# Will this change to a Trainium2 kernel pass its check?

The kernel runs 3 model parts in a row (nomic, lumina, bloom560) on the 8 cores of one Trainium2 chip. It is written with Tile and Bass and kept as a source tree under src/, which a build step joins into one file. The check builds it, runs it in the instruction-level simulator with the race detector on, and compares the outputs with a reference. The source before the change passes.

## The change

~~~diff
--- a/src/common/attention.py
+++ b/src/common/attention.py
@@ -6,11 +6,11 @@
 from src.common.sems import Ring, Slot
 SCALE = 0.125
 MAXROWS = slice(64, 66)
-LAG, RESUME = 2, 4
+LAG, RESUME = 2, 5
 def constants(KT, QT, V):
     return [(KT[64:128, :, :], 0.0), (QT[64:128, :, :], 0.0), (V[:, :, :, 64:128], 1.0), (KT[MAXROWS, :, :], -1.0)]
 class Attention:
-    def __init__(self, core, region, sums_region, queries, unit, keys, rows_on_dve):
+    def __init__(self, core, region, sums_region, queries, unit, keys, rows_on_dve, keep):
         self.core, self.queries, self.unit, self.keys = core, queries, unit, keys
         self.tiles, self.per_head = keys // 128, queries // unit
         self.width = keys // (2 * -(-keys // (2 * BANK)))
@@ -23,7 +23,9 @@
         self.scaled, self.moved = [], core.pe.mark()
         self.probs = Ring(Slot(region.take(f"att_p{i}", [128, unit], BF16)) for i in range(7))
         self.sums = Slot(sums_region.take("att_sums", [64, unit], F32))
-        self.kept = Slot(sums_region.take("att_kept", [128, unit], F32))
+        self.keep = keep
+        if keep:
+            self.kept = Slot(sums_region.take("att_kept", [128, unit], F32))
     def bind(self, KT, QT, KA, QA, V, dest, wide, narrow, product):
         self.KT, self.QT, self.KA, self.QA, self.V, self.dest = KT, QT, KA, QA, V, dest
         self.wide, self.narrow, self.product = wide, narrow, product
@@ -99,7 +101,8 @@
         later = {}
         for u in range(units):
             for kt in range(n):
-                step = kt + LAG if u == 0 else max(kt + LAG, RESUME + kt // 2)
+                resume = RESUME - 1 if self.keep else RESUME if self.beside[u] else RESUME + 1
+                step = kt + LAG if u == 0 else max(kt + LAG, resume + kt // 2)
                 later.setdefault(u * n + step, []).append((u, kt))
         for u in range(units):
             self.rows_ready.wait(self.core.nc.tensor)
@@ -110,8 +113,12 @@
                 self._scores(u, kt, exps)
                 for pu, pkt in later.get(u * n + kt, []):
                     self._product(pu, pkt, exps)
-                if u and kt in (1, 2, 3):
-                    (self._keep, self._invert, self._scale)[kt - 1](u - 1)
+                if u and kt == 1:
+                    self._keep(u - 1)
+                if u and kt == (2 if self.keep else 1):
+                    self._invert(u - 1)
+                if u and kt == (3 if self.keep else 2):
+                    self._scale(u - 1)
                 for f in at.get(kt, []):
                     f()
                 if u + 1 < units and kt == n - 1:
@@ -119,10 +126,10 @@
         for step in range(units * n, units * n + n):
             for pu, pkt in later.get(step, []):
                 self._product(pu, pkt, exps)
-        self.kept, self.copied = Slot(self.product.view[:, 0:self.unit]), self.multiplied
+        self.keep = False
+        self._keep(units - 1)
         self._invert(units - 1)
         self._scale(units - 1)
-        self.product.give(self.scaled[-1])
         return self.core.dve.mark()
     def _scores(self, u, kt, exps):
         core = self.core
@@ -148,6 +155,9 @@
         self.multiplied = done
     def _keep(self, u):
         v = self.core.nc.vector
+        if not self.keep:
+            self.kept, self.copied = Slot(self.product.view[:, 0:self.unit]), self.multiplied
+            return
         self.kept.take(v)
         self.multiplied.wait(v)
         self.copied = self.core.dve.by(v.tensor_copy(self.kept.view[:, :], self.product.view[:, 0:self.unit]))
@@ -164,5 +174,7 @@
         mark = core.dve.by(v.tensor_mul(self.dest(h, slice(w * j, w * (j + 1))), self.kept.view[0:64, :], self.sums.view[:, :]))
         self.kept.give(mark)
         self.sums.give(mark)
+        if not self.keep:
+            self.product.give(mark)
         self.scaled.append(mark)
 
--- a/src/lumina/attention.py
+++ b/src/lumina/attention.py
@@ -7,7 +7,7 @@
     return after[0]
 def bound(core):
     t = core.t
-    att = Attention(core, t["l_att_at"], t["l_att_at"], T, UNIT, T, rows_on_dve=False)
+    att = Attention(core, t["l_att_at"], t["l_att_at"], T, UNIT, T, rows_on_dve=False, keep=False)
     def dest(h, cols):
         return t["l_mixA"][64 * h:64 * (h + 1), cols] if h < 2 else t["l_mixB"][:, cols]
     att.bind(t["l_KT"], t["l_QT"], t["l_KA"], t["l_QA"], t["l_V"], dest, core.banks.wide(0, 2), core.banks.ring(4, 5, 6), core.banks.slot[7])
--- a/src/nomic/attention.py
+++ b/src/nomic/attention.py
@@ -9,7 +9,7 @@
     return mark
 def bound(core):
     t = core.t
-    att = Attention(core, t["n_att_at"], t["n_sums_at"], OWN, UNIT, T, rows_on_dve=True)
+    att = Attention(core, t["n_att_at"], t["n_sums_at"], OWN, UNIT, T, rows_on_dve=True, keep=True)
     def dest(h, cols):
         return t["n_mixA"][64 * h:64 * (h + 1), cols] if h < 2 else t["n_mixB"][:, cols]
     att.bind(t["n_KT"], t["n_QT"], t["n_KA"], t["n_QA"], t["n_V"], dest, core.banks.wide(0, 2), core.banks.ring(4, 5, 6), core.banks.slot[7])
~~~

## Review

The diff makes the copy of the PSUM product into att_kept optional and moves the calls of _invert and _scale. This look, taken from the hunks of src/common/attention.py, asks how the unpatched file sets product, kept and probs.

~~~text
$ cat -n src/common/attention.py | sed -n '1,80p'
1	from functools import partial
2	from concourse import mybir
3	from src.common.banks import BANK
4	from src.common.core import BF16, F32
5	from src.common.mm import accumulate
6	from src.common.sems import Ring, Slot
7	SCALE = 0.125
8	MAXROWS = slice(64, 66)
9	LAG, RESUME = 2, 4
10	def constants(KT, QT, V):
11	    return [(KT[64:128, :, :], 0.0), (QT[64:128, :, :], 0.0), (V[:, :, :, 64:128], 1.0), (KT[MAXROWS, :, :], -1.0)]
12	class Attention:
13	    def __init__(self, core, region, sums_region, queries, unit, keys, rows_on_dve):
14	        self.core, self.queries, self.unit, self.keys = core, queries, unit, keys
15	        self.tiles, self.per_head = keys // 128, queries // unit
16	        self.width = keys // (2 * -(-keys // (2 * BANK)))
17	        self.parts = keys // (2 * self.width)
18	        self.rows_on_dve = rows_on_dve
19	        qt = queries // 128
20	        self.part = region.take("att_part", [128, qt, 2 * self.parts, 3], F32)
21	        self.top = region.take("att_top", [128, qt, 3], F32)
22	        self.split = region.take("att_split", [128, qt, 2], BF16)
23	        self.scaled, self.moved = [], core.pe.mark()
24	        self.probs = Ring(Slot(region.take(f"att_p{i}", [128, unit], BF16)) for i in range(7))
25	        self.sums = Slot(sums_region.take("att_sums", [64, unit], F32))
26	        self.kept = Slot(sums_region.take("att_kept", [128, unit], F32))
27	    def bind(self, KT, QT, KA, QA, V, dest, wide, narrow, product):
28	        self.KT, self.QT, self.KA, self.QA, self.V, self.dest = KT, QT, KA, QA, V, dest
29	        self.wide, self.narrow, self.product = wide, narrow, product
30	    def _tiles(self, j):
31	        return range(-(-j * self.unit // 128), -(-(j + 1) * self.unit // 128))
32	    def _pair(self, q, p):
33	        at = p * self.width
34	        rows = (slice(0, 64), slice(64, 128))
35	        self._maxima([(self.QA[r, 128 * q:128 * (q + 1)], self.KA[r, at:at + self.width]) for r in rows], self.part[:, q, p, 0:2], "X")
36	    def _single(self, q, p):
37	        keys = [slice((2 * p + b) * self.width, (2 * p + b + 1) * self.width) for b in range(2)]
38	        self._maxima([(self.QT[:, 2, 128 * q:128 * (q + 1)], self.KT[:, 2, k]) for k in keys], self.part[:, q, p, 2:3], "XY")
39	    def _maxima(self, operands, out, axes):
40	        core, v = self.core, self.core.nc.vector
41	        slot = self.wide.next()
42	        pair = slot.take(core.nc.tensor)
43	        for b, (lhsT, rhs) in enumerate(operands):
44	            inst = accumulate(core, pair[:, b, 0:self.width], [(lhsT, rhs)])
45	        core.pe.by(inst).wait(v)
46	        slot.give(core.dve.by(v.tensor_reduce(out, pair[:, :, 0:self.width], getattr(mybir.AxisListType, axes), mybir.AluOpType.max)))
47	    def _split(self, u):
48	        core, v, (h, j) = self.core, self.core.nc.vector, self.units[u]
49	        span = slice(self._tiles(j)[0], self._tiles(j)[-1] + 1)
50	        parts = self.parts * (2 if h < 2 else 1)
51	        core.dve.mark().wait(v)
52	        self.moved.wait(v)
53	        top = self.part[:, span, 0, h]
54	        if parts > 1:
55	            top = self.top[:, span, h]
56	            core.dve.by(v.tensor_reduce(top, self.part[:, span, 0:parts, h], mybir.AxisListType.X, mybir.AluOpType.max)).wait(v)
57	        core.dve.by(v.tensor_copy(self.split[:, span, 0], top)).wait(v)
58	        self.ready = core.dve.by(v.tensor_sub(self.split[:, span, 1], top, self.split[:, span, 0]))
59	    def _move(self, u):
60	        core, v, pe, (h, j) = self.core, self.core.nc.vector, self.core.nc.tensor, self.units[u]
61	        first, last = self._tiles(j)[0], self._tiles(j)[-1] + 1
62	        slot = self.wide.next()
63	        pair = slot.take(pe)
64	        self.ready.wait(pe)
65	        for q in range(first, last):
66	            at = 128 * (q - first)
67	            inst = core.nc.tensor.matmul(pair[0:2, 0, at:at + 128], lhsT=self.split[:, q, :], rhs=core.c["ident"],
68	                                         start=True, stop=True)
69	        done = self.moved = core.pe.by(inst)
70	        out, in_ = self.QT[MAXROWS, h, 128 * first:128 * last], pair[0:2, 0, 0:128 * (last - first)]
71	        if self.rows_on_dve:
72	            done.wait(v)
73	            mark = core.dve.by(v.tensor_copy(out, in_))
74	        else:
75	            mark = core.on_act(out, in_, "Copy", (done,))
76	        slot.give(mark)
77	        self.rows_ready = mark
78	    def _plan(self, order, extra):
79	        a, b = order
80	        units = [(2, a), (2, b)] + [(h, j) for j in order for h in range(2)]
~~~

The diff also changes the step at which products resume. This look, from the later hunks of src/common/attention.py, asks which waits and gives stand in the run loop, _scores, _product, _keep and _invert before the change.

~~~text
$ cat -n src/common/attention.py | sed -n '81,160p'
81	        pairs = {j: [partial(self._pair, q, p) for q in self._tiles(j) for p in range(2 * self.parts)] for j in order}
82	        singles = {j: [partial(self._single, q, p) for q in self._tiles(j) for p in range(self.parts)] for j in order}
83	        some, half = len(pairs[a]) // 4, len(pairs[b]) // 2
84	        split = [partial(self._split, u) for u in range(6)]
85	        return units, singles[a], [[*singles[b], split[1], *pairs[a][:some]], [*pairs[a][some:], split[2]], [split[3], *pairs[b][:half]],
86	                                   [*pairs[b][half:], split[4]], [split[5], *extra[::2]], list(extra[1::2])]
87	    def begin(self, order, extra=()):
88	        self.units, maxima, self.beside = self._plan(order, extra)
89	        for f in maxima:
90	            f()
91	            self.core.warm(self.product, 1, self.unit // 512 * 256 + 256)
92	    def open(self):
93	        self._split(0)
94	        self.core.warm(self.product, 2)
95	        self._move(0)
96	    def run(self):
97	        units = len(self.units)
98	        exps, n = {}, self.tiles
99	        later = {}
100	        for u in range(units):
101	            for kt in range(n):
102	                step = kt + LAG if u == 0 else max(kt + LAG, RESUME + kt // 2)
103	                later.setdefault(u * n + step, []).append((u, kt))
104	        for u in range(units):
105	            self.rows_ready.wait(self.core.nc.tensor)
106	            at = {}
107	            for i, job in enumerate(self.beside[u]):
108	                at.setdefault(i * n // len(self.beside[u]), []).append(job)
109	            for kt in range(n):
110	                self._scores(u, kt, exps)
111	                for pu, pkt in later.get(u * n + kt, []):
112	                    self._product(pu, pkt, exps)
113	                if u and kt in (1, 2, 3):
114	                    (self._keep, self._invert, self._scale)[kt - 1](u - 1)
115	                for f in at.get(kt, []):
116	                    f()
117	                if u + 1 < units and kt == n - 1:
118	                    self._move(u + 1)
119	        for step in range(units * n, units * n + n):
120	            for pu, pkt in later.get(step, []):
121	                self._product(pu, pkt, exps)
122	        self.kept, self.copied = Slot(self.product.view[:, 0:self.unit]), self.multiplied
123	        self._invert(units - 1)
124	        self._scale(units - 1)
125	        self.product.give(self.scaled[-1])
126	        return self.core.dve.mark()
127	    def _scores(self, u, kt, exps):
128	        core = self.core
129	        h, j = self.units[u]
130	        slot = self.narrow.next()
131	        ps = slot.take(core.nc.tensor)[:, 0:self.unit]
132	        done = core.pe.by(accumulate(core, ps, [(self.KT[:, h, 128 * kt:128 * (kt + 1)], self.QT[:, h, self.unit * j:self.unit * (j + 1)])]))
133	        p = self.probs.next()
134	        p.take(core.nc.scalar)
135	        mark = core.on_act(p.view[:, :], ps, "Exp", (done,), scale=SCALE)
136	        slot.give(mark)
137	        exps[u, kt] = (p, mark)
138	    def _product(self, u, kt, exps):
139	        core, h = self.core, self.units[u][0]
140	        p, mark = exps.pop((u, kt))
141	        if kt == 0:
142	            self.product.take(core.nc.tensor)
143	        mark.wait(core.nc.tensor)
144	        ps = self.product.view[:, 0:self.unit]
145	        inst = core.nc.tensor.matmul(ps, lhsT=self.V[:, kt, h, :], rhs=p.view[:, :], start=kt == 0, stop=kt == self.tiles - 1)
146	        done = core.pe.by(inst)
147	        p.give(done)
148	        self.multiplied = done
149	    def _keep(self, u):
150	        v = self.core.nc.vector
151	        self.kept.take(v)
152	        self.multiplied.wait(v)
153	        self.copied = self.core.dve.by(v.tensor_copy(self.kept.view[:, :], self.product.view[:, 0:self.unit]))
154	        self.product.give(self.copied)
155	    def _invert(self, u):
156	        core = self.core
157	        self.sums.take(core.nc.scalar)
158	        ln = core.on_act(self.sums.view[:, :], self.kept.view[64:128, :], "Ln", (self.copied,))
159	        self.inverse = core.on_act(self.sums.view[:, :], self.sums.view[:, :], "Exp", (ln,), scale=-1.0)
160	    def _scale(self, u):
~~~

Lines 138-154 show the product bank's guard is product.take at kt 0 against product.give after the copy. Hazards: an early product overwriting unread sums; wrong multiplied used; probs ring of 7 waiting on later PE products; a mark already superseded; region offsets shrinking without att_kept. This look, from the import on line 6, asks what Slot.take, give and Ring.next do.

~~~text
$ cat -n src/common/sems.py | sed -n '1,60p'
1	class Mark:
2	    def __init__(self, count, n):
3	        self.count, self.n = count, n
4	    def wait(self, eng):
5	        self.count.wait(eng, self.n)
6	class Count:
7	    def __init__(self, tc, name):
8	        self.sem, self.n, self.passed = tc.alloc_semaphore(name), 0, {}
9	    def by(self, inst, step=1):
10	        inst.then_inc(self.sem, step)
11	        self.n += step
12	        return Mark(self, self.n)
13	    def mark(self):
14	        return Mark(self, self.n)
15	    def wait(self, eng, n):
16	        key = str(eng.engine)
17	        if n > self.passed.get(key, 0):
18	            eng.wait_ge(self.sem, n)
19	            self.passed[key] = n
20	class Slot:
21	    def __init__(self, view):
22	        self.view, self.owed = view, []
23	    def take(self, *engs):
24	        for mark in self.owed:
25	            for eng in engs:
26	                mark.wait(eng)
27	        return self.view
28	    def give(self, *marks):
29	        self.owed = list(marks)
30	class Ring:
31	    def __init__(self, slots):
32	        self.slots, self.turn = list(slots), 0
33	    def next(self):
34	        slot = self.slots[self.turn % len(self.slots)]
35	        self.turn += 1
36	        return slot
~~~

The hunks drop att_kept from a region in lumina and keep it in nomic, so the bytes after it may move. This look, from the names in src/lumina/attention.py and src/nomic/attention.py, asks where l_att_at, n_att_at, n_sums_at and the kept and warm names are set or used.

~~~text
$ grep -rnE 'l_att_at|n_att_at|n_sums_at|att_kept|att_sums|def warm|\.warm\(|banks\.slot|\.kept|\.begin\(|\.open\(\)|\.run\(\)' src
src/schedule.py:39:        nomic.begin(core, region)
src/common/core.py:31:    def warm(self, bank, n, columns=512):
src/common/attention.py:25:        self.sums = Slot(sums_region.take("att_sums", [64, unit], F32))
src/common/attention.py:26:        self.kept = Slot(sums_region.take("att_kept", [128, unit], F32))
src/common/attention.py:91:            self.core.warm(self.product, 1, self.unit // 512 * 256 + 256)
src/common/attention.py:94:        self.core.warm(self.product, 2)
src/common/attention.py:122:        self.kept, self.copied = Slot(self.product.view[:, 0:self.unit]), self.multiplied
src/common/attention.py:151:        self.kept.take(v)
src/common/attention.py:153:        self.copied = self.core.dve.by(v.tensor_copy(self.kept.view[:, :], self.product.view[:, 0:self.unit]))
src/common/attention.py:158:        ln = core.on_act(self.sums.view[:, :], self.kept.view[64:128, :], "Ln", (self.copied,))
src/common/attention.py:164:        mark = core.dve.by(v.tensor_mul(self.dest(h, slice(w * j, w * (j + 1))), self.kept.view[0:64, :], self.sums.view[:, :]))
src/common/attention.py:165:        self.kept.give(mark)
src/nomic/flow.py:36:    core.warm(core.banks.slot[4], 8)
src/nomic/flow.py:66:    att.begin((0, 1), [lambda: l_prep.spread(core)])
src/nomic/flow.py:67:    att.open()
src/nomic/flow.py:69:    att.run()
src/nomic/flow.py:72:    core.warm(core.banks.slot[7], 6)
src/nomic/flow.py:73:    core.params.turn(core.banks.slot[4])
src/nomic/flow.py:96:    own = l_hand.turn(core, core.banks.slot[4], xn)
src/nomic/plan.py:15:    core.t["n_att_at"] = s
src/nomic/plan.py:43:    core.t["n_sums_at"] = Region(core, k.at, P, (N_QKV, N_ATT))
src/nomic/finish.py:14:        core.banks.slot[2 * n + j].give(mark)
src/nomic/attention.py:12:    att = Attention(core, t["n_att_at"], t["n_sums_at"], OWN, UNIT, T, rows_on_dve=True)
src/nomic/attention.py:15:    att.bind(t["n_KT"], t["n_QT"], t["n_KA"], t["n_QA"], t["n_V"], dest, core.banks.wide(0, 2), core.banks.ring(4, 5, 6), core.banks.slot[7])
src/nomic/ffn.py:28:        ps = core.banks.slot[first + j].take(pe)[0:rows, 0:HALF]
src/nomic/ffn.py:39:        core.banks.slot[j].give(marks[-1])
src/nomic/out_proj.py:13:            tiles.append((rows, at, slice(HALF * j, HALF * (j + 1)), name, core.banks.slot[2 * n + j].take(pe)[0:rows, 0:HALF]))
src/nomic/out_proj.py:39:            core.banks.slot[(2 if name == "main" else 0) + j].give(mark)
src/nomic/out_proj.py:41:    banks = core.banks.slot[4], core.banks.slot[5]
src/nomic/prep.py:30:        core.warm(core.banks.slot[4], 2)
src/lumina/flow.py:29:    core.warm(core.banks.slot[1], 4)
src/lumina/flow.py:35:    att.begin((1, 0), [partial(l_out.gate, core, k) for k in range(KD)])
src/lumina/flow.py:36:    att.open()
src/lumina/flow.py:38:    att.run()
src/lumina/flow.py:53:    core.warm(core.banks.slot[7], 11)
src/lumina/plan.py:29:    core.t["l_att_at"] = Region(core, P_WORK, P_WORK + 12800, (L_ATT, L_ATT))
src/lumina/mod.py:9:    ps = core.banks.slot[6].take(pe)
src/lumina/mod.py:16:    mark = core.dve.by(v.tensor_add(t["l_modc"][:, :], core.banks.slot[6].view[:, 0:MODS], core.params.col("l_b_mod", 0, MODS)))
src/lumina/mod.py:17:    core.banks.slot[6].give(mark)
src/lumina/fold.py:32:    bank = core.banks.slot[6]
(49 lines in all)
~~~

Slot.take waits on marks last owed, so a probs slot retaken before its product was emitted would lose its guard. The grep put l_att_at at lumina/plan.py:29 and the lumina run at lumina/flow.py:35-38. This look asks what runs beside and after it and who reuses bank 7.

~~~text
$ cat -n src/lumina/flow.py | sed -n '1,60p'
1	from functools import partial
2	from src.bloom import attention as b_att
3	from src.bloom import cache as b_cache
4	from src.bloom import flow as bloom
5	from src.common.rope import Rope
6	from src.lumina import attention as l_att
7	from src.lumina import ffn as l_ffn
8	from src.lumina import finish as l_fin
9	from src.lumina import out_proj as l_out
10	from src.lumina import qkv as l_qkv
11	from src.lumina.config import EARLY, FT, KD, UNIT
12	def layer(core, exchange, near, far, y_came):
13	    pe, v = core.nc.tensor, core.nc.vector
14	    for m in near:
15	        m.wait(pe)
16	    rope = Rope(core, core.t["l_rope_at"], UNIT, "pairs", core.banks.ring(0, 1), core.banks.ring(2, 3), core.banks.ring(4, 5))
17	    vring = core.banks.ring(6, 7)
18	    for chunk in range(2):
19	        if chunk:
20	            far.wait(pe)
21	        for i, kind in enumerate(("keys", "queries", "single")):
22	            rope.run(l_qkv.job(core, kind, chunk))
23	            if chunk == 0 or i:
24	                l_qkv.value(core, vring, 3 * chunk + i)
25	    rope.flush()
26	    l_qkv.value(core, vring, 3)
27	    for b in (6, 7):
28	        l_qkv.value(core, vring, b)
29	    core.warm(core.banks.slot[1], 4)
30	    core.dve.mark().wait(pe)
31	    core.l_padded.wait(pe)
32	    far.wait(v)
33	    b_cache.values(core, core.now())
34	    att = l_att.bound(core)
35	    att.begin((1, 0), [partial(l_out.gate, core, k) for k in range(KD)])
36	    att.open()
37	    core.act.mark().wait(pe)
38	    att.run()
39	    core.banks.unwide(att.wide)
40	    arrived = l_att.send(core, exchange, att.scaled)
41	    x2 = l_out.project(core, arrived)
42	    projected = core.pe.mark()
43	    marks = l_out.normalize(core, x2)
44	    came, next_came = l_out.share(core, exchange, marks)
45	    blocks, next_ready = l_out.join(core, came, next_came)
46	    b_att.prepare(core)
47	    core.stream.hold(came)
48	    core.l_units.load(3, [projected])
49	    free = [*core.now(), y_came.left]
50	    b_att.loads(core)
51	    b_cache.projections(core, free)
52	    l_ffn.start(core)
53	    core.warm(core.banks.slot[7], 11)
54	    for m in (blocks, *marks):
55	        m.wait(pe)
56	    l_ffn.hidden(core, core.l_units, (4, 5))
57	    next_ready.wait(pe)
58	    l_ffn.hidden(core, core.l_units, range(EARLY))
59	    parts_came = l_ffn.early(core, exchange, core.dve.mark())
60	    core.stream.hold(parts_came)
~~~

The same grep showed warm defined at src/common/core.py:31, called on the product bank by begin and open. Which semaphores do warm, on_act, pe and dve use, and does warm take the slot or only its view?

~~~text
$ cat -n src/common/core.py | sed -n '1,70p'
1	from concourse import mybir
2	from src.common.arena import Arena
3	from src.common.banks import Banks
4	from src.common.sems import Count
5	from src.common.stream import Stream
6	F32, BF16 = mybir.dt.float32, mybir.dt.bfloat16
7	class Core:
8	    def __init__(self, tc, ins):
9	        nc = self.nc = tc.nc
10	        self.tc, self.ins = tc, {name: tensor[:] for name, tensor in ins.items()}
11	        self.pe, self.act, self.dve = Count(tc, "pe"), Count(tc, "act"), Count(tc, "dve")
12	        self.arena = Arena(nc)
13	        self.banks = Banks(nc)
14	        self.pool = Count(tc, "pool")
15	        landed = {}
16	        self.stream, self.front = Stream(tc, nc.sync, "stream", 12, landed), Stream(tc, nc.scalar, "front", 12, landed)
17	        self.t, self.dram, self.counts, self.alu = {}, {}, {}, mybir.AluOpType
18	    def place(self, name, shape, dtype, offset, life):
19	        self.t[name] = self.arena.place(name, shape, dtype, offset, life)
20	        return self.t[name]
21	    def count(self, name):
22	        if name not in self.counts:
23	            self.counts[name] = Count(self.tc, name)
24	        return self.counts[name]
25	    def now(self):
26	        return [c.mark() for c in (self.pe, self.act, self.dve)]
27	    def mark_all(self, *engs):
28	        for m in self.now():
29	            for eng in engs:
30	                m.wait(eng)
31	    def warm(self, bank, n, columns=512):
32	        ps = bank.take(self.nc.tensor)
33	        self.zeros_ready.wait(self.nc.tensor)
34	        for _ in range(n):
35	            self.nc.tensor.matmul(ps[:, 0:columns], lhsT=self.t["zeros"][:, 0:128], rhs=self.t["zeros"][:, 0:columns], start=True, stop=True)
36	    def pin_table(self):
37	        self.nc.scalar.preload_act_table_set("natural_log_exp_and_others")
38	    def on_pool(self, inst):
39	        return self.pool.by(inst)
40	    def on_act(self, out, in_, func="Copy", after=(), **kw):
41	        for m in after:
42	            m.wait(self.nc.scalar)
43	        return self.act.by(self.nc.scalar.activation(out, in_, getattr(mybir.ActivationFunctionType, func), **kw))
~~~

The same grep showed l_att_at set at src/lumina/plan.py:29 as a Region from P_WORK to P_WORK + 12800. What else lies in that range, and does any tile's offset depend on att_kept having been taken there?

~~~text
$ cat -n src/lumina/plan.py | sed -n '1,60p'
1	from src.common.arena import Region
2	from src.common.core import BF16, F32
3	from src.common.layout import END, F1, F2, FFN_STATE, KEYS, P, P_FOLDED, P_MOD, P_TABLES, P_WORK, S, W, WO
4	from src.common.norms import Moments
5	from src.common.stages import L_ATT, L_FFN, L_FIN, L_OUT, L_QKV, N_ATT, N_FFN, N_FIN, N_OUT, N_PREP, N_QKV
6	from src.lumina.config import BLOCK, D, EARLY, FT, HEADS, KD, KX, MODS, NEXT, PAIR, T
7	def place(core, low):
8	    w = Region(core, W, W + 9 * 6144, (L_QKV, L_FFN))
9	    for i in range(9):
10	        w.take(f"l_kept{i}" if i < 2 else f"l_unit{i - 2}", [128, 3072], BF16)
11	    w = Region(core, FFN_STATE + 18432, F2, (L_FFN, L_FFN))
12	    for i in range(7, 10):
13	        w.take(f"l_unit{i}", [128, 3072], BF16)
14	    Region(core, WO, F2, (L_QKV, L_OUT)).take("l_wo", [128, KD, D], BF16)
15	    Region(core, P, P_FOLDED, (N_PREP, N_FFN)).take("l_wraw", [128, KD, 3 * 64 * HEADS], BF16)
16	    Region(core, P_FOLDED, P_MOD, (N_FFN, L_QKV)).take("l_wf", [128, KX, 3 * 64 * HEADS], BF16)
17	    Region(core, P_MOD, P_TABLES, (N_PREP, N_OUT)).take("l_wmod", [128, KD, MODS * 128], BF16)
18	    low.take("l_cs", [128, 2, T // 128, 32], BF16)
19	    e = Region(core, P_TABLES, S, (N_PREP, N_ATT))
20	    e.take("l_nat", [128, T // 128, 256], BF16)
21	    Region(core, P_TABLES, S, (N_FFN, L_OUT)).take("l_m2", [128, D], BF16)
22	    e.life = (N_QKV, L_QKV)
23	    e.take("l_tabT", [128, 2, T], BF16)
24	    low.take("l_m5", [128, D], BF16)
25	    Region(core, P_WORK, S, (N_FFN, N_FFN)).take("l_fold", [128, 2, 3 * 64 * HEADS], F32)
26	    Region(core, P_WORK, S, (N_FIN, N_FIN)).take("l_xn", [128, D // 2], BF16)
27	    Region(core, P_MOD, P_WORK, (N_FIN, L_QKV)).take("l_xnT", [128, 8, KX, BLOCK], BF16)
28	    core.t["l_rope_at"] = Region(core, P_WORK, P_TABLES, (L_QKV, L_QKV))
29	    core.t["l_att_at"] = Region(core, P_WORK, P_WORK + 12800, (L_ATT, L_ATT))
30	    o = Region(core, P_WORK, P_WORK + 10400, (L_OUT, L_OUT))
31	    o.take("l_xn2", [128, D], BF16)
32	    o.at += 3072
33	    Region(core, o.at, S, (L_FIN, L_FIN)).take("l_gated_y", [128, 512], F32)
34	    o.take("l_h2T_own", [128, KD, BLOCK], BF16, (L_OUT, L_FFN))
35	    e = Region(core, P + 16384, P_WORK, (L_OUT, L_FIN))
36	    e.take("l_h2b", [128, KD, NEXT], BF16)
37	    e.take("l_x2b", [128, 8, NEXT], F32)
38	    e.take("l_bparts", [128, 1024], BF16)
39	    e.take("l_x2b_own", [128, 8, NEXT], F32)
40	    e.take("l_h2b_own", [128, KD, NEXT], BF16)
41	    e.life = (L_FFN, L_FIN)
42	    e.take("l_hidb", [128, EARLY, NEXT], BF16)
43	    e.take("l_silu", [128, 2, PAIR + NEXT], BF16)
44	    core.t["spare"] = e
45	    s = Region(core, S, END, (N_PREP, L_FIN))
46	    s.take("l_scond", [128, KD], BF16)
47	    s.take("l_modc", [128, MODS], F32)
48	    s.take("l_modT", [128, 8, MODS], F32)
49	    s.take("l_plus", [128, 2, KD], F32)
50	    s.take("l_modb", [128, 8 * MODS], BF16)
51	    s.take("l_bias", [128, 2, 3], F32)
52	    s.take("l_vbias", [1, 64 * HEADS], BF16)
53	    s.take("l_ones", [1, 128], BF16)
54	    core.t["l_mo"] = [Moments(s, f"l_mo{i}", 4) for i in range(2)]
55	    core.t["small"] = s
56	    a = Region(core, F2, P, (L_QKV, L_ATT))
57	    a.take("l_KT", [128, HEADS, T], BF16)
58	    a.take("l_QT", [128, HEADS, T], BF16)
59	    a.take("l_V", [128, T // 128, HEADS, 128], BF16)
60	    a.life = (L_ATT, L_OUT)
~~~

In the lumina/plan.py lines shown, l_att_at is a Region with life L_ATT, while warm takes the slot before writing. The key count T remains unread, and the earlier output was cut at 40 of 49 lines. This look asks who constructs Attention, who uses RESUME, kept or the product bank, and what T, UNIT and OWN are.

~~~text
$ grep -rnE '\bAttention\b|RESUME|\.kept\b|\.copied|^(T|UNIT|OWN|KD|HEADS|D)\b.*=|^[A-Z, ]*\b(T|UNIT|OWN|KD)\b[A-Z, ]*=|\.multiplied|\.scaled|\.product\b' src
src/bloom/config.py:2:KD = D // 128
src/common/attention.py:9:LAG, RESUME = 2, 4
src/common/attention.py:12:class Attention:
src/common/attention.py:23:        self.scaled, self.moved = [], core.pe.mark()
src/common/attention.py:26:        self.kept = Slot(sums_region.take("att_kept", [128, unit], F32))
src/common/attention.py:29:        self.wide, self.narrow, self.product = wide, narrow, product
src/common/attention.py:91:            self.core.warm(self.product, 1, self.unit // 512 * 256 + 256)
src/common/attention.py:94:        self.core.warm(self.product, 2)
src/common/attention.py:102:                step = kt + LAG if u == 0 else max(kt + LAG, RESUME + kt // 2)
src/common/attention.py:122:        self.kept, self.copied = Slot(self.product.view[:, 0:self.unit]), self.multiplied
src/common/attention.py:125:        self.product.give(self.scaled[-1])
src/common/attention.py:142:            self.product.take(core.nc.tensor)
src/common/attention.py:144:        ps = self.product.view[:, 0:self.unit]
src/common/attention.py:148:        self.multiplied = done
src/common/attention.py:151:        self.kept.take(v)
src/common/attention.py:152:        self.multiplied.wait(v)
src/common/attention.py:153:        self.copied = self.core.dve.by(v.tensor_copy(self.kept.view[:, :], self.product.view[:, 0:self.unit]))
src/common/attention.py:154:        self.product.give(self.copied)
src/common/attention.py:158:        ln = core.on_act(self.sums.view[:, :], self.kept.view[64:128, :], "Ln", (self.copied,))
src/common/attention.py:164:        mark = core.dve.by(v.tensor_mul(self.dest(h, slice(w * j, w * (j + 1))), self.kept.view[0:64, :], self.sums.view[:, :]))
src/common/attention.py:165:        self.kept.give(mark)
src/common/attention.py:167:        self.scaled.append(mark)
src/nomic/config.py:1:T, D, FF, E = 1280, 768, 3072, 64
src/nomic/config.py:2:KD = D // 128
src/nomic/config.py:3:HEADS = 3
src/nomic/config.py:6:OWN = 4 * BLOCK
src/nomic/config.py:7:UNIT = 2 * BLOCK
src/nomic/flow.py:71:    arrived = n_att.send(core, exchange, att.scaled)
src/nomic/attention.py:1:from src.common.attention import Attention, constants
src/nomic/attention.py:12:    att = Attention(core, t["n_att_at"], t["n_sums_at"], OWN, UNIT, T, rows_on_dve=True)
src/nomic/ffn.py:6:OWN, SIB, RESTS = slice(0, MAIN), slice(MAIN, 2 * MAIN), slice(2 * MAIN, UNIT)
src/lumina/config.py:1:T, D, FF, E = 1024, 1536, 4096, 64
src/lumina/config.py:2:KD, KX = D // 128, D // 256
src/lumina/config.py:3:HEADS = 3
src/lumina/config.py:6:UNIT = 512
src/lumina/flow.py:40:    arrived = l_att.send(core, exchange, att.scaled)
src/lumina/attention.py:1:from src.common.attention import Attention, constants
src/lumina/attention.py:10:    att = Attention(core, t["l_att_at"], t["l_att_at"], T, UNIT, T, rows_on_dve=False)
src/lumina/ffn.py:11:        self.kept = Ring(Slot(t[f"l_kept{i}"]) for i in range(2))
src/lumina/ffn.py:18:            slot = (self.kept if name == "d" and j < 2 else self.ring).next()
~~~

src/lumina/flow.py:35-41 passes l_out.gate as the jobs beside the units and then calls project. In lumina's out_proj, which the import on line 9 names, do gate and project touch bank 7, banks 4 to 6 or the mix tiles, and with which waits?

~~~text
$ cat -n src/lumina/out_proj.py | sed -n '1,60p'
1	from src.common.banks import half_words
2	from src.common.mm import accumulate, transposes
3	from src.common.norms import rstd
4	from src.lumina.config import BLOCK, D, EPS, KD, NEXT, QUARTER
5	def gate(core, k):
6	    wo, v = core.t["l_wo"], core.nc.vector
7	    core.stream.need(v, "l_wo")
8	    core.wo_ready = core.dve.by(v.tensor_mul(wo[:, k, :], wo[:, k, :], core.t["l_m2"][:, :]))
9	def project(core, arrived):
10	    t, pe, v = core.t, core.nc.tensor, core.nc.vector
11	    core.wo_ready.wait(pe)
12	    quarters = [slice(QUARTER * q, QUARTER * (q + 1)) for q in range(4)]
13	    banks = [core.banks.slot[q].take(pe)[:, 0:QUARTER] for q in range(4)]
14	    for q, ps in enumerate(banks):
15	        at = QUARTER * q % (D // 2)
16	        accumulate(core, ps, [(core.c["ident"], t["n_y_main"][:, at:at + QUARTER])], stop=False)
17	    for marks, ks in ((arrived[:1], range(4)), (arrived[1:2], range(4, 8))):
18	        for m in marks:
19	            m.wait(pe)
20	        for ps, cols in zip(banks, quarters):
21	            accumulate(core, ps, [(t["l_mixT"][:, k, :], t["l_wo"][:, k, cols]) for k in ks], start=False, stop=False)
22	    arrived[2].wait(pe)
23	    for m in arrived:
24	        m.left.wait(core.nc.scalar)
25	    for q, (ps, cols) in enumerate(zip(banks, quarters)):
26	        done = core.pe.by(accumulate(core, ps, [(t["l_mixT"][:, k, :], t["l_wo"][:, k, cols]) for k in range(8, KD)], start=False))
27	        kept = core.on_act(t["l_x2"][:, cols], ps, "Copy", (done,))
28	        core.banks.slot[q].give(kept)
29	        kept.wait(v)
30	        core.dve.by(v.bn_stats(t["l_mo"][1].raw[:, q, :], t["l_x2"][:, cols]))
31	    return core.dve.mark()
32	def normalize(core, ready):
33	    t, pe, v = core.t, core.nc.tensor, core.nc.vector
34	    mo = t["l_mo"][1]
35	    ready.wait(v)
36	    agg = core.dve.by(v.bn_aggr(mo.mv[:, :], mo.raw[:, :, :]))
37	    inv = rstd(core, mo, 128, EPS, [agg])
38	    inv.wait(v)
39	    agg.wait(v)
40	    banks = core.banks.slot[4], core.banks.slot[5]
41	    ps = [half_words(b.take(pe))[:, 0:KD // 2 * BLOCK].rearrange("p (k c) -> p k c", c=BLOCK) for b in banks]
42	    for half in range(2):
43	        cols = slice(D // 2 * half, D // 2 * (half + 1))
44	        core.dve.by(v.tensor_scalar(t["l_xn2"][:, cols], t["l_x2"][:, cols], mo.mean(128), mo.inv(128), core.alu.subtract, core.alu.mult)).wait(pe)
45	        ks = range(KD // 2 * half, KD // 2 * (half + 1))
46	        turned = core.pe.by(transposes(core, [(ps[k % 2][:, k // 2, :], t["l_xn2"][:, 128 * k:128 * (k + 1)]) for k in ks]))
47	    turned.wait(v)
48	    flat = t["l_modT"][:, :, :].rearrange("p r m -> p (r m)")
49	    for k in range(KD):
50	        out, gain, bias = t["l_h2T_own"][:, k, :], t["l_plus"][:, 1, k:k + 1], flat[:, 3 * KD + k:3 * KD + k + 1]
51	        if k % 2:
52	            a = core.on_act(out, ps[1][:, k // 2, :], "Identity", (turned, core.mod_ready), scale=gain, bias=bias)
53	        else:
54	            d = core.dve.by(v.tensor_scalar(out, ps[0][:, k // 2, :], gain, bias, core.alu.mult, core.alu.add))
55	    banks[0].give(d)
56	    banks[1].give(a)
57	    return a, d
58	def share(core, exchange, marks):
59	    t, pe, v = core.t, core.nc.tensor, core.nc.vector
60	    came = exchange.post("l_h2T", lambda r: [(r ^ 1, t["l_h2T"][:, :, :], t["l_h2T_own"][:, :, :])], marks)
~~~

lumina/config.py gives T = 1024 and UNIT = 512, and project and gate do not name bank 7, l_mixA or l_mixB, while project reads l_mixT; both constructor calls are in the diff. The body of _scale has been printed only in part. Does _scale wait on the inverse before reading the product bank, which the diff then gives back to the tensor engine?

~~~text
$ cat -n src/common/attention.py | sed -n '155,168p'
155	    def _invert(self, u):
156	        core = self.core
157	        self.sums.take(core.nc.scalar)
158	        ln = core.on_act(self.sums.view[:, :], self.kept.view[64:128, :], "Ln", (self.copied,))
159	        self.inverse = core.on_act(self.sums.view[:, :], self.sums.view[:, :], "Exp", (ln,), scale=-1.0)
160	    def _scale(self, u):
161	        core, w, v = self.core, self.unit, self.core.nc.vector
162	        h, j = self.units[u]
163	        self.inverse.wait(v)
164	        mark = core.dve.by(v.tensor_mul(self.dest(h, slice(w * j, w * (j + 1))), self.kept.view[0:64, :], self.sums.view[:, :]))
165	        self.kept.give(mark)
166	        self.sums.give(mark)
167	        self.scaled.append(mark)
~~~

The hunk in src/lumina/attention.py shows bound and dest; flow.py:40 hands att.scaled to send. Which marks does send use, by which index, and are l_mixA and l_mixB written or read there?

~~~text
$ cat -n src/lumina/attention.py | sed -n '1,50p'
1	from src.common.attention import Attention, constants
2	from src.lumina.config import BLOCK, T, UNIT
3	def surround(core, exchange, after):
4	    t = core.t
5	    for view, value in constants(t["l_KT"], t["l_QT"], t["l_V"]):
6	        after = [exchange.chore(lambda pool, view=view, value=value: pool.memset(view, value), after)]
7	    return after[0]
8	def bound(core):
9	    t = core.t
10	    att = Attention(core, t["l_att_at"], t["l_att_at"], T, UNIT, T, rows_on_dve=False)
11	    def dest(h, cols):
12	        return t["l_mixA"][64 * h:64 * (h + 1), cols] if h < 2 else t["l_mixB"][:, cols]
13	    att.bind(t["l_KT"], t["l_QT"], t["l_KA"], t["l_QA"], t["l_V"], dest, core.banks.wide(0, 2), core.banks.ring(4, 5, 6), core.banks.slot[7])
14	    return att
15	def send(core, exchange, scaled):
16	    t = core.t
17	    def moves(which, slots):
18	        def of(r):
19	            out = []
20	            for s in slots:
21	                cols = slice(BLOCK * s, BLOCK * (s + 1))
22	                if which == "A":
23	                    out.append((r ^ s, t["l_mixT"][:, s if s > 3 else 8 + s, :], t["l_mixA"][:, cols]))
24	                else:
25	                    row = 64 * (r % 2)
26	                    out.append((r ^ s, t["l_mixT"][row:row + 64, s // 2, :], t["l_mixB"][:, cols]))
27	            return out
28	        return of
29	    return [exchange.post("l_mix_b", moves("B", range(8)), [scaled[1]]), exchange.post("l_mix_far", moves("A", range(4, 8)), [scaled[3]]),
30	            exchange.post("l_mix_near", moves("A", range(4)), [scaled[5]])]
~~~

src/common/core.py:13 builds Banks, and both bind calls hand banks.wide(0, 2), ring(4, 5, 6) and slot[7]. Are those disjoint PSUM banks, how wide is slot[7] in words against UNIT = 512 and BANK, and does unwide touch slot 7?

~~~text
$ cat -n src/common/banks.py | sed -n '1,60p'
1	from concourse import mybir
2	from src.common.sems import Ring, Slot
3	F32, BF16 = mybir.dt.float32, mybir.dt.bfloat16
4	BANK = 512
5	class Banks:
6	    def __init__(self, nc):
7	        self.all = nc.alloc_psum_tensor("psum_all", [128, 8 * BANK], F32)
8	        self.slot = [Slot(self.all[:, BANK * b:BANK * (b + 1)]) for b in range(8)]
9	    def ring(self, *numbers):
10	        return Ring([self.slot[b] for b in numbers])
11	    def wide(self, *firsts):
12	        ring = Ring([Slot(self.pair(b)) for b in firsts])
13	        for slot, b in zip(ring.slots, firsts):
14	            slot.give(*self.slot[b].owed, *self.slot[b + 1].owed)
15	        return ring
16	    def unwide(self, ring):
17	        for slot, b in zip(ring.slots, (0, 2)):
18	            self.slot[b].give(*slot.owed)
19	            self.slot[b + 1].give(*slot.owed)
20	    def pair(self, b):
21	        return self.all[:, BANK * b:BANK * (b + 2)].rearrange("p (b c) -> p b c", b=2)
22	def half_words(view):
23	    return view.bitcast(BF16)
~~~

_scale waits on the inverse at line 163 before the multiplication; send uses scaled indices 1, 3 and 5, whose order is kept; slot[7] is 512 words, apart from the pairs at banks 0-3 and ring 4-6.

## Verdict

1. Change: lumina drops the att_kept copy, so Ln and tensor_mul read bank 7 directly; nomic keeps the copy and resumes at 5-1=4 as before.
2. Bank 7 overwrite: before, _keep gave the bank after the copy (154). Now _scale gives its DVE mark at kt 2. That multiplication waits on the inverse (163), which follows Ln on ACT (158-159). product.take (142) waits on it at step 5 or 6, after the give was emitted, unless PE has already waited for one as late.
3. Complete sum: T=1024 gives n=8. The last product is due at max(9, 5+3) or max(9, 6+3) = 9, kt 1 of the next unit, emitted before _keep. Hence multiplied is the final matmul, and Ln waits on it.
4. Probs ring of seven: score kt+7 retakes the slot of kt. Product kt runs no later than max(kt+2, 6+kt//2), a bound of at most kt+6, equal at kt 0. Its give precedes the take; this margin weighs most and it holds.
5. Blocking: each wait in these paths names a mark already emitted, so in-order engines form no cycle.
6. Memory: att_kept was the last take in l_att_at (20-26), so other offsets stay. Banks 0-3, 4-6 and 7 are disjoint.
7. End: keep=False makes _keep rebind to the bank and _scale give it, as lines 122-125 did, before flow.py:53 warms slot 7. scaled keeps its order for send.

Forecast: passes.

## The check

~~~text
tile_stack_nomic_lumina_bloom560.py: 50 modules, 2235 lines
Relative error of output 0 in the simulator: 4.426e-03
Relative error of output 1 in the simulator: 5.041e-03
Relative error of output 2 in the simulator: 6.368e-03
1 passed
~~~

## What the pass rests on

The check passed, as forecast, but that shows no cause. The safety seems to rest most on the give of bank 7 to the tensor engine after the multiplication in _scale. Which exact lines of the changed file carry this give, and do the lines around it order the bank in any other way?

~~~text
$ cat -n src/common/attention.py | sed -n '122,181p'
122	                for f in at.get(kt, []):
123	                    f()
124	                if u + 1 < units and kt == n - 1:
125	                    self._move(u + 1)
126	        for step in range(units * n, units * n + n):
127	            for pu, pkt in later.get(step, []):
128	                self._product(pu, pkt, exps)
129	        self.keep = False
130	        self._keep(units - 1)
131	        self._invert(units - 1)
132	        self._scale(units - 1)
133	        return self.core.dve.mark()
134	    def _scores(self, u, kt, exps):
135	        core = self.core
136	        h, j = self.units[u]
137	        slot = self.narrow.next()
138	        ps = slot.take(core.nc.tensor)[:, 0:self.unit]
139	        done = core.pe.by(accumulate(core, ps, [(self.KT[:, h, 128 * kt:128 * (kt + 1)], self.QT[:, h, self.unit * j:self.unit * (j + 1)])]))
140	        p = self.probs.next()
141	        p.take(core.nc.scalar)
142	        mark = core.on_act(p.view[:, :], ps, "Exp", (done,), scale=SCALE)
143	        slot.give(mark)
144	        exps[u, kt] = (p, mark)
145	    def _product(self, u, kt, exps):
146	        core, h = self.core, self.units[u][0]
147	        p, mark = exps.pop((u, kt))
148	        if kt == 0:
149	            self.product.take(core.nc.tensor)
150	        mark.wait(core.nc.tensor)
151	        ps = self.product.view[:, 0:self.unit]
152	        inst = core.nc.tensor.matmul(ps, lhsT=self.V[:, kt, h, :], rhs=p.view[:, :], start=kt == 0, stop=kt == self.tiles - 1)
153	        done = core.pe.by(inst)
154	        p.give(done)
155	        self.multiplied = done
156	    def _keep(self, u):
157	        v = self.core.nc.vector
158	        if not self.keep:
159	            self.kept, self.copied = Slot(self.product.view[:, 0:self.unit]), self.multiplied
160	            return
161	        self.kept.take(v)
162	        self.multiplied.wait(v)
163	        self.copied = self.core.dve.by(v.tensor_copy(self.kept.view[:, :], self.product.view[:, 0:self.unit]))
164	        self.product.give(self.copied)
165	    def _invert(self, u):
166	        core = self.core
167	        self.sums.take(core.nc.scalar)
168	        ln = core.on_act(self.sums.view[:, :], self.kept.view[64:128, :], "Ln", (self.copied,))
169	        self.inverse = core.on_act(self.sums.view[:, :], self.sums.view[:, :], "Exp", (ln,), scale=-1.0)
170	    def _scale(self, u):
171	        core, w, v = self.core, self.unit, self.core.nc.vector
172	        h, j = self.units[u]
173	        self.inverse.wait(v)
174	        mark = core.dve.by(v.tensor_mul(self.dest(h, slice(w * j, w * (j + 1))), self.kept.view[0:64, :], self.sums.view[:, :]))
175	        self.kept.give(mark)
176	        self.sums.give(mark)
177	        if not self.keep:
178	            self.product.give(mark)
179	        self.scaled.append(mark)
~~~

A data race carries the name RaceCondition. Without the give, the tensor engine would write bank 7 while the vector engine may read it. Does the library give the rule by which two accesses count as ordered?

~~~text
$ grep -rnE 'RaceCondition|race detector|race_detect|vector clock|happens.before' lib/concourse
(library or docs, not printed)
~~~

Where keep is False, the listing shows no other give of bank 7 than line 178 (line 164 gives it after the copy); grep pointed to race_detector.pyi, lines 41-54, which names PsumBankConflict as a kind of RaceCondition, but did not show the ordering rule. The patch keeps the final give and drops the earlier ones. Does a race at bank 7 follow?

Line 178 hands bank 7 back between lumina's units with the mark of the multiplication in _scale. The first product matmul of the next unit waits on that mark through product.take at line 149, unless PE has already waited for one as late. Without it the owed list holds older marks, so PE may start a new sum in the bank while DVE still reads the old one at line 174. In unit 4 the jobs are split[5] and gates, which take no wide bank, so likely nothing else makes PE wait for that DVE read. The kernel should fail as a data race.

~~~diff
--- a/src/common/attention.py
+++ b/src/common/attention.py
@@ -175,6 +175,7 @@
         self.kept.give(mark)
         self.sums.give(mark)
         if not self.keep:
-            self.product.give(mark)
+            if u == len(self.units) - 1:
+                self.product.give(mark)
         self.scaled.append(mark)
 
~~~

Data race: the build should succeed, and the race detector should raise RaceCondition or PsumBankConflict on PSUM bank 7, between a matmul of _product at line 152 and the tensor_mul at line 174, in lumina's attention.

~~~text
tile_stack_nomic_lumina_bloom560.py: 50 modules, 2236 lines
E   concourse.bass_interp.WorkerRaceCondition: Worker process crashed during simulation: 1 (exit code 1), 2 (exit code 1), 3 (exit code 1), 4 (exit code 1), 5 (exit code 1), 6 (exit code 1), 7 (exit code 1), 8 (exit code 1)
E   Worker 1 raised bass_rust.PsumBankConflict: PSUM bank conflict (core 0): PE WRITE(psum_all) and the earlier DVE READ(psum_all) both use PSUM bank 7, partitions 0-31, and nothing orders them: the earlier instruction is DVE instruction #281 and engine PE is only synchronized with DVE instructions through #280. Two engines may not access one 2048-byte PSUM bank within the same 32-partition quadrant at the same time, reads included and whether or not their bytes overlap (here partitions 0-63 on DVE and 0-127 on PE): the bank is one single-ported RAM per partition and the hardware does not arbitrate. On trn2 the NEFF runs to completion and NRT reports TRAINIUM_NC_ERROR_TYPE_PSUM_COLLISION (NRT_EXEC_COMPLETED_WITH_ERR, code 1004), a colliding read can return corrupted data and a colliding Activation or DVE write is mostly dropped; measured for every pairing of a PE write, an Activation read or write and a DVE read or write in one block, clean across quadrants and across banks. Order the two with a semaphore wait, or put them on different banks. (neuron-cc's scheduler fences such pairs,
E   Prior Instruction I-2983 : DVE TensorTensor wait:S[act]>=197 out=[dt.bfloat16@timed_kernel/l_mixB_189_set:[[1024, 64], [1, 512]]] in=[dt.float32@psum_all_set+3584:[[4096, 64], [1, 512]], dt.float32@timed_kernel/att_sums_2752_set:[[512, 64], [1, 512]]] op=AluOpType.mult  update:S[dve]++1 layer=timed_kernel
E   Current Instruction I-3005 :  PE Matmult out=[dt.float32@psum_all_set+3584:[[4096, 128], [1, 512]]] in=[dt.bfloat16@timed_kernel/att_p2_2747_set:[[512, 128], [1, 512]], dt.bfloat16@timed_kernel/l_V_187_set:[[3072, 128], [1, 128]]] start_tensor_calc=True stop_tensor_calc=False tile_size=(128, 128) tile_position=(0, 0)  update:S[pe]++1 layer=timed_kernel
E   Prior READ AP: PhysicalAccessPattern(ap=[[4096, 64], [1, 512]], offset=3584, dtype=dt.float32, dynamic_ap_info=None, memref='psum_all', memsetref='psum_all_set', shape_register=None, bass_ap=None)
E   Current WRITE AP: PhysicalAccessPattern(ap=[[4096, 128], [1, 512]], offset=3584, dtype=dt.float32, dynamic_ap_info=None, memref='psum_all', memsetref='psum_all_set', shape_register=None, bass_ap=None)
E   Prior Instruction Traceback:
E     File "test_sim_stack_nomic_lumina_bloom560.py", line 1161, in test_tile_stack_nomic_lumina_bloom560
E       _rtest()
E     File "test_sim_stack_nomic_lumina_bloom560.py", line 867, in test_tile_stack_nomic_lumina_bloom560
E       _ret = tile_stack_nomic_lumina_bloom560_kernel(tc, ins, outs)
E     File "src/main.py:8, in tile_stack_nomic_lumina_bloom560_kernel
E       schedule__run(tc, ins, outs)
E     File "src/schedule.py:40, in schedule__run
E       lumina_flow__layer(core, exchange, *nomic_flow__layer(core, exchange))
E     File "src/lumina/flow.py:38, in lumina_flow__layer
E       att.run()
E     File "src/common/attention.py:121, in run
E       self._scale(u - 1)
E     File "src/common/attention.py:174, in _scale
E       mark = core.dve.by(v.tensor_mul(self.dest(h, slice(w * j, w * (j + 1))), self.kept.view[0:64, :], self.sums.view[:, :]))
E   Current Instruction Traceback:
E     File "test_sim_stack_nomic_lumina_bloom560.py", line 1161, in test_tile_stack_nomic_lumina_bloom560
E       _rtest()
E     File "test_sim_stack_nomic_lumina_bloom560.py", line 867, in test_tile_stack_nomic_lumina_bloom560
E       _ret = tile_stack_nomic_lumina_bloom560_kernel(tc, ins, outs)
E     File "src/main.py:8, in tile_stack_nomic_lumina_bloom560_kernel
E       schedule__run(tc, ins, outs)
E     File "src/schedule.py:40, in schedule__run
E       lumina_flow__layer(core, exchange, *nomic_flow__layer(core, exchange))
E     File "src/lumina/flow.py:38, in lumina_flow__layer
E       att.run()
E     File "src/common/attention.py:115, in run
E       self._product(pu, pkt, exps)
E     File "src/common/attention.py:152, in _product
E       inst = core.nc.tensor.matmul(ps, lhsT=self.V[:, kt, h, :], rhs=p.view[:, :], start=kt == 0, stop=kt == self.tiles - 1)
E   (The other workers' errors are in this exception's `raised`, and on stderr.)
1 failed
~~~

## Why

In lumina, src/common/attention.py no longer copies bank 7 into att_kept between units: Ln in _invert and tensor_mul in _scale read the bank itself. _scale waits on the inverse, which follows Ln, then gives the bank with its DVE mark; at product.take PE waits for that mark unless it has already waited for one as late. With this give dropped between units, worker 1 raised PsumBankConflict: a PE product matmul into bank 7 was unordered with DVE instruction #281, the tensor_mul into l_mixB. That run tests neither the probs ring's margin nor the new resume steps. In these runs, giving bank 7 to PE between units with the mark of its last DVE reader, copy or multiplication, held; withholding the multiplication's mark in lumina failed.

Read before the verdict: src/common/attention.py:1-80, src/common/attention.py:81-160, src/common/sems.py:1-60, src/lumina/flow.py:1-60, src/common/core.py:1-70, src/lumina/plan.py:1-60, src/lumina/out_proj.py:1-60, src/common/attention.py:155-168, src/lumina/attention.py:1-50, src/common/banks.py:1-60.
